# Will this change to a Trainium2 kernel pass its check?

The kernel runs 3 model parts in a row (lintf, moonenc, read2) on the 8 cores of one Trainium2 chip. It is written with Tile and Bass and kept as a source tree under src/, which a build step joins into one file. The check builds it, runs it in the instruction-level simulator with the race detector on, and compares the outputs with a reference. The source before the change passes.

## The change

~~~diff
--- a/src/lintf/program.py
+++ b/src/lintf/program.py
@@ -1,6 +1,7 @@
 from src.common import banks, exchange, warm
 from src.common.names import AF
-from src.lintf import merge, mix, mlp, norm1, project
+from src.lintf import late, merge, mix, mlp, norm1, project
+from src.lintf.config import LATE_WINDOWS
 from src.moonenc import program as moonenc
 from src.moonenc.project import tables
 from src.read2 import fill
@@ -95,7 +96,8 @@
     K.act.preload_act_table(AF.Exp)
     mlp.bias(K)
     mlp.total(K, 0)
-    fill.window(K, WINDOWS["part"])
+    K.pe.wait_ge(K.lm.pa, 2)
+    late.window(K, LATE_WINDOWS[0])
     for p in (1, 2, 3):
         mlp.total(K, p)
 
--- a/src/moonenc/program.py
+++ b/src/moonenc/program.py
@@ -20,7 +20,6 @@
     K.pool.sem_inc(T.vec, 1)
     for e in (K.pe, K.act, K.dve):
         e.wait_ge(T.vec, 6)
-    fill.wait_all(K, K.pe, WINDOWS["part"].stop)
     for l in range(2):
         if l == 0:
             x, moved = lintf_mlp.result(K)
@@ -29,8 +28,7 @@
             normed.centered(K, mlp.result(K), T.dvA, T.poA, C.DV_A)
         project.scaled(K, l)
         if l == 0:
-            late.window(K, LC.LATE_WINDOWS[0])
-            spin(4, 2)
+            spin(4, 5)
         else:
             fill.turns(K, WINDOWS["norm1"])
             spin(2, 1)
--- a/src/order.py
+++ b/src/order.py
@@ -6,10 +6,10 @@
 OWN = ("l.xo", "m.cos", "m.sin")
 REST = (
     ("lm", "land_mix", 16), ("lm", "out_mix", 16), "r.tab0",
-    ("lm", "land_h3", 16), ("lm", "out_h", 64), "r.tab1", "m.wq0", "m.wk0", "m.wv0",
-    ("lm", "land_p3", 16), ("lm", "out_p", 64), "m.wo0", "m.up00", "m.up01", "m.b_up0",
-    ("mm", "land_qkv0", 16), ("mm", "out_qkv0", 32), "m.dn00", "m.dn01", "m.wq1", "m.wk1", "m.wv1",
-    ("mm", "land_mix0", 16), ("mm", "out_mix0", 16), "r.tab2", "r.tab3",
+    ("lm", "land_h3", 16), ("lm", "out_h", 64), "m.wq0", "m.wk0", "m.wv0", "m.up00", "m.up01", "m.b_up0",
+    ("lm", "land_p3", 16), ("lm", "out_p", 64), "m.wo0", "r.tab1",
+    ("mm", "land_qkv0", 16), ("mm", "out_qkv0", 32), "m.dn00", "m.dn01", "r.tab2",
+    ("mm", "land_mix0", 16), ("mm", "out_mix0", 16), "m.wq1", "m.wk1", "m.wv1", "r.tab3",
     ("mm", "peC", 4), "m.wo1", ("mm", "peC", 9), "m.up10", "m.up11", "m.b_up1",
     ("mm", "land_qkv1", 16), ("mm", "out_qkv1", 32), "m.dn10", "m.dn11", "r.g_m", "r.g_out", "r.tab4",
     ("mm", "land_mix1", 16), ("mm", "out_mix1", 16), "r.gate", "r.up", "r.wd", "r.tab5",
--- a/src/read2/config.py
+++ b/src/read2/config.py
@@ -5,15 +5,14 @@
 SLOT = (2, 1, 3, 0, 4, 5)
 _WINDOWS = {
     "h": ((5, "dve"), (6, "dve"), (7, "dve"), (4, "act")),
-    "part": ((5, "act"), (6, "dve"), (3, "act")),
     "mix0": ((2, "dve"),),
     "norm1": ((5, "dve"), (6, "dve")),
     "qkv1": ((7, "act"), (0, "dve"), (1, "act")),
     "v1": ((4, "dve"),),
     "second1": ((7, "act"), (0, "dve")),
-    "h1": ((5, "act"), (7, "dve"), (6, "act"), (4, "dve"), (3, "act")),
+    "h1": ((5, "act"), (7, "dve"), (6, "act"), (4, "dve"), (3, "act"), (2, "dve"), (5, "dve")),
     "pt": ((6, "act"), (7, "dve"), (3, "act"), (2, "dve")),
-    "h2": ((6, "act"), (4, "dve"), (5, "act"), (7, "dve"), (3, "act")),
+    "h2": ((6, "act"), (4, "dve"), (5, "act"), (7, "dve"), (3, "act"), (6, "dve")),
 }
 _BLOCKS = [(g, b) for g in range(6) for b in range(4)]
 UNITS = _BLOCKS[:12] + [(0, 4), (1, 4), (2, 4)] + _BLOCKS[12:16] + [(3, 4)] + _BLOCKS[16:20] + [(4, 4)] + _BLOCKS[20:] + [(5, 4)]
~~~

## Review

The diff moves late.window(K, LATE_WINDOWS[0]) from src/moonenc/program.py to src/lintf/program.py, drops window part and reorders REST in src/order.py. What do lines 80 to 140 of src/lintf/program.py show of the engine order around mlp.total and fill.window of part?

~~~text
$ cat -n src/lintf/program.py | sed -n '80,140p'
80	    fill.window(K, WINDOWS["h"])
81	    fill.wait_all(K, K.pe, WINDOWS["h"].stop)
82	    mlp.up(K, 0)
83	    mlp.up(K, 1)
84	    for i in (0, 1):
85	        mlp.down(K, i)
86	    mlp.send(K, 0)
87	    mlp.up(K, 2)
88	    mlp.up(K, 3)
89	    for i in (2, 3):
90	        mlp.down(K, i)
91	    mlp.send(K, 1)
92	    for i in (4, 5):
93	        mlp.down(K, i)
94	        mlp.send(K, i - 2)
95	    K.act.preload_act_table(AF.Exp)
96	    mlp.bias(K)
97	    mlp.total(K, 0)
98	    fill.window(K, WINDOWS["part"])
99	    for p in (1, 2, 3):
100	        mlp.total(K, p)
~~~

The earlier lines did not show late.window itself. What does src/lintf/late.py read, write and wait for, and on which engines and banks?

~~~text
$ cat -n src/lintf/late.py | sed -n '1,80p'
1	from src.common import banks, exchange, gaps, mm
2	from src.common.names import AF, OP, P
3	from src.lintf import config as C
4	def columns(n):
5	    return slice(C.NEXT + C.LATE_N * n, C.NEXT + C.LATE_N * (n + 1))
6	def window(K, units):
7	    pe, act, dve, L, M = K.pe, K.act, K.dve, K.l, K.lm
8	    for u in units:
9	        i, at = u // 2, columns(u % 2)
10	        for w in gaps.before(C.LATE, u):
11	            by = C.LATE[w][1]
12	            pe.wait_ge(M.bd if by == "dve" else M.ba, gaps.count(C.LATE, w + 1, by))
13	        acc = banks.bank(K.pairs, C.LATE[u][0])[:, : C.LATE_N]
14	        mm.chain(pe, acc, [(L.hid[:, m, i * P : (i + 1) * P], L.wd[:, m, at]) for m in range(4)]).then_inc(M.bp, 1)
15	        if C.LATE[u][1] == "dve":
16	            dve.wait_ge(M.bp, u + 1)
17	            dve.tensor_copy(L.part[:, i, at], acc).then_inc(M.bd, 1)
18	        else:
19	            act.wait_ge(M.bp, u + 1)
20	            act.activation(L.part[:, i, at], acc, AF.Copy).then_inc(M.ba, 1)
21	def send(K, half):
22	    pool, L, M = K.pool, K.l, K.lm
23	    pool.wait_ge(K.mm.land_qkv0, 16)
24	    pool.wait_ge(M.bd, gaps.count(C.LATE, 6 * half + 6, "dve"))
25	    pool.wait_ge(M.ba, gaps.count(C.LATE, 6 * half + 6, "act"))
26	    tiles, at = slice(3 * half, 3 * half + 3), slice(C.NEXT, C.D)
27	    mark = M.land_b1 if half else M.land_b0
28	    exchange.scatter(pool, L.got[:, tiles, at], L.part[:, tiles, at], mark, M.out_b, "R (S r) i c -> S (R r) i c", r=16)
29	def total(K, pair):
30	    pe, dve, L, M, c = K.pe, K.dve, K.l, K.lm, K.c
31	    pe.wait_ge(M.land_b0, 16)
32	    pe.wait_ge(M.land_b1, 16)
33	    row = slice(C.ROW_D, C.ROW_D + 1)
34	    for n in range(2):
35	        at = columns(n)
36	        pairs = [(c.ones[row, :96], c.rows[row, at])] + [(c.pick[:, 80 - 16 * i : 176 - 16 * i], L.got[:, i, at]) for i in range(6)]
37	        acc = banks.bank(K.pairs, 2 * pair + n)[:96, : C.LATE_N]
38	        mm.chain(pe, acc, pairs).then_inc(M.bs, 1)
39	        dve.wait_ge(M.bs, n + 1)
40	        dve.tensor_tensor(L.y[:, at], acc, L.x2[:, at], OP.add).then_inc(M.y, 1)
41	def wait_all(K, engine, units):
42	    engine.wait_ge(K.lm.bd, gaps.count(C.LATE, units, "dve"))
43	    engine.wait_ge(K.lm.ba, gaps.count(C.LATE, units, "act"))
~~~

The earlier lines did not show LATE_WINDOWS. Which turns, banks and engines does src/lintf/config.py list for LATE_WINDOWS[0]?

~~~text
$ cat -n src/lintf/config.py | sed -n '1,80p'
1	D, TILES, KB, EPS = 1024, 6, 8, 1e-5
2	HALF = 384
3	OWN = 96
4	PIECES = ((0, 1), (1, 1), (2, 2), (4, 2))
5	SENDS = ((0, 2), (2, 2), (4, 1), (5, 1))
6	NEXT, LATE_N = 416, 304
7	LATE = ((5, "act"), (7, "act"), (6, "act"), (5, "act"), (7, "dve"), (6, "act"), (5, "dve"), (7, "dve"), (4, "act"), (5, "dve"), (7, "act"), (6, "act"))
8	LATE_WINDOWS = (range(0, 3), range(3, 7), range(7, 10), range(10, 12))
9	G_A, B_A, G_M, B_M = ([4 * j + v for j in range(8)] for v in range(4))
10	B_UP = 48
11	VEC, VEC_UP = 0, 64
12	ROW_O, ROW_D, ROW_QK = 0, 32, 96
~~~

The earlier lines did not show the second program. What does src/moonenc/program.py run around the removed fill.wait_all and the removed late.window, and which waits remain?

~~~text
$ cat -n src/moonenc/program.py | sed -n '1,80p'
1	from src.common import banks, warm
2	from src.lintf import config as LC
3	from src.lintf import late
4	from src.lintf import mlp as lintf_mlp
5	from src.moonenc import attend, mlp, normed, project
6	from src.moonenc import config as C
7	from src.read2 import fill
8	from src.read2.config import WINDOWS
9	def prepare(K):
10	    K.pool.memset(K.m.hM[96:, 3, :], 1.0).then_inc(K.mm.vec, 1)
11	    for n, t in enumerate((K.m.qT, K.m.kT)):
12	        K.pool.wait_ge(K.mm.vec, 3 + n)
13	        K.pool.memset(t[:], 0.0).then_inc(K.mm.vec, 1)
14	def run(K):
15	    M, T = K.m, K.mm
16	    def spin(bank, count):
17	        warm.spin(K.pe, K.c.ident, banks.bank(K.pairs, bank), count)
18	    for n, sends in (("ready", 1), ("mix", 1), ("h", 4)):
19	        K.pool.wait_ge(getattr(K.lm, "out_" + n), 16 * sends)
20	    K.pool.sem_inc(T.vec, 1)
21	    for e in (K.pe, K.act, K.dve):
22	        e.wait_ge(T.vec, 6)
23	    fill.wait_all(K, K.pe, WINDOWS["part"].stop)
24	    for l in range(2):
25	        if l == 0:
26	            x, moved = lintf_mlp.result(K)
27	            normed.centered(K, [(x, (K.lm.sm, 1))], T.dvA, T.poA, 0, moved)
28	        else:
29	            normed.centered(K, mlp.result(K), T.dvA, T.poA, C.DV_A)
30	        project.scaled(K, l)
31	        if l == 0:
32	            late.window(K, LC.LATE_WINDOWS[0])
33	            spin(4, 2)
34	        else:
35	            fill.turns(K, WINDOWS["norm1"])
36	            spin(2, 1)
37	        ready = [(T.dvA, 3)] if l == 0 else [(T.dvA, C.DV_A + 4), (T.acA, C.AC_A + 1)]
38	        normed.turned(K, M.hT, C.GAIN + 2 * l, 0, T.peA, T.acA, l * C.PE_A, *ready)
39	        if l:
40	            mlp.kept(K)
41	        spin(2 if l else 4, 2)
42	        project.sums(K, l)
43	        project.turn_by_position(K, l)
44	        if l == 0:
45	            late.window(K, LC.LATE_WINDOWS[1])
46	            late.send(K, 0)
47	            late.wait_all(K, K.pe, LC.LATE_WINDOWS[1].stop)
48	        else:
49	            fill.free(K)
50	            fill.out(K, WINDOWS["norm1"], "dve")
51	            K.pe.wait_ge(T.acC, C.AC_C)
52	            fill.window(K, WINDOWS["qkv1"])
53	            K.pe.wait_ge(T.acA, project.base_ac(l) + C.AC_A)
54	            fill.window(K, WINDOWS["v1"])
55	            fill.wait_all(K, K.pe, WINDOWS["v1"].stop)
56	        attend.run(K, l)
57	        if l == 0:
58	            late.window(K, LC.LATE_WINDOWS[2])
59	            fill.window(K, WINDOWS["mix0"])
60	            mlp.merge(K, l, lambda: (late.window(K, LC.LATE_WINDOWS[3]), spin(0, 5), fill.wait_all(K, K.pe, WINDOWS["mix0"].stop)))
61	            late.send(K, 1)
62	            late.wait_all(K, K.pe, 12)
63	        else:
64	            late.total(K, 1)
65	            mlp.merge(K, l, lambda: (fill.turns(K, WINDOWS["second1"]), spin(5, 3)))
66	            fill.out(K, WINDOWS["second1"], "act")
67	            fill.out(K, WINDOWS["second1"], "dve")
68	        mlp.hidden(K, l)
69	        fill.wait_all(K, K.pe, WINDOWS["second1" if l else "mix0"].stop)
70	        mlp.second(K, l)
~~~

The earlier lines did not show the filler. Which waits, banks and tiles does src/read2/fill.py use in window, turns and wait_all?

~~~text
$ cat -n src/read2/fill.py | sed -n '1,80p'
1	from src.common import banks, gaps, mm
2	from src.common.names import AF, P
3	from src.common.stream import RING
4	from src.read2 import config as C
5	from src.order import N
6	def wait_all(K, engine, units):
7	    engine.wait_ge(K.rm.fd, gaps.count(C.FILL, units, "dve"))
8	    engine.wait_ge(K.rm.fa, gaps.count(C.FILL, units, "act"))
9	def free(K):
10	    K.pool.wait_ge(K.lm.out_b, 16 * 2)
11	    K.pool.sem_inc(K.mm.vec, 1)
12	    for e in (K.act, K.dve):
13	        e.wait_ge(K.mm.vec, 7)
14	def turns(K, units):
15	    pe, R = K.pe, K.r
16	    for u in units:
17	        g, b = C.UNITS[u]
18	        for w in gaps.before(C.FILL, u):
19	            by = C.FILL[w][1]
20	            pe.wait_ge(K.rm.fd if by == "dve" else K.rm.fa, gaps.count(C.FILL, w + 1, by))
21	        load = N[f"r.tab{g}"]
22	        pe.wait_ge(K.ring[load % RING], 16 * (load // RING + 1))
23	        out = banks.half(K.pairs, C.FILL[u][0])
24	        if b < 4:
25	            pairs = [(out[:, t * P : (t + 1) * P], R.tab[:, g * C.TILES + t, b * P : (b + 1) * P]) for t in range(C.TILES)]
26	        else:
27	            pairs = [(out[64 * (t // 4) : 64 * (t // 4) + 64, (t % 4) * P : (t % 4 + 1) * P], R.tab[:, g * C.TILES + t, 512:]) for t in range(C.TILES)]
28	        mm.turn(pe, K.c.ident, pairs).then_inc(K.rm.fp, 1)
29	def out(K, units, engine):
30	    R = K.r
31	    for u in units:
32	        if C.FILL[u][1] != engine:
33	            continue
34	        g, b = C.UNITS[u]
35	        src = banks.half(K.pairs, C.FILL[u][0])
36	        dst, src = (R.tabT[:, C.SLOT[g], b, :], src) if b < 4 else (R.tab4[:, g, :], src[:, :512])
37	        if engine == "dve":
38	            K.dve.wait_ge(K.rm.fp, u + 1)
39	            K.dve.tensor_copy(dst, src).then_inc(K.rm.fd, 1)
40	        else:
41	            K.act.wait_ge(K.rm.fp, u + 1)
42	            K.act.activation(dst, src, AF.Copy).then_inc(K.rm.fa, 1)
43	def window(K, units):
44	    turns(K, units)
45	    out(K, units, "act")
46	    out(K, units, "dve")
~~~

The lines showed the moved window on banks 5, 7 and 6, fill units renumbered from 4, and loads reordered. Open hazards: banks against mlp.down and mlp.total, L.part bytes, ring counts, waits dropped. Which files does src list?

~~~text
$ wc -l src/*
    1 src/NAME
  206 src/build.py
   24 src/common/arena.py
    7 src/common/banks.py
   35 src/common/consts.py
    6 src/common/exchange.py
    4 src/common/gaps.py
   10 src/common/mm.py
    9 src/common/names.py
   13 src/common/norm.py
    5 src/common/softmax.py
   13 src/common/stream.py
   12 src/common/vectors.py
    6 src/common/warm.py
   12 src/lintf/config.py
   43 src/lintf/late.py
   32 src/lintf/loads.py
   89 src/lintf/merge.py
   94 src/lintf/mix.py
   78 src/lintf/mlp.py
   75 src/lintf/norm1.py
   53 src/lintf/plan.py
  100 src/lintf/program.py
   80 src/lintf/project.py
   12 src/main.py
  103 src/moonenc/attend.py
   13 src/moonenc/config.py
   24 src/moonenc/loads.py
  110 src/moonenc/mlp.py
   64 src/moonenc/normed.py
   52 src/moonenc/plan.py
   70 src/moonenc/program.py
   63 src/moonenc/project.py
   17 src/order.py
   43 src/read2/combine.py
   24 src/read2/config.py
   46 src/read2/fill.py
   16 src/read2/loads.py
  110 src/read2/mlp.py
   61 src/read2/plan.py
   17 src/read2/program.py
  124 src/read2/readout.py
   80 src/schedule.py
 2056 total
~~~

The lines of src/lintf/program.py call mlp.up, mlp.down, mlp.send and mlp.total without showing banks. Which banks and semaphores do they use in src/lintf/mlp.py, and what does pa count?

~~~text
$ cat -n src/lintf/mlp.py | sed -n '1,80p'
1	from src.common import banks, exchange, mm
2	from src.common.names import AF, OP, P
3	from src.common.stream import RING
4	from src.lintf import config as C
5	from src.order import N
6	DOWN = (7, 0, 1)
7	def up(K, p):
8	    pe, act, L, M, c = K.pe, K.act, K.l, K.lm, K.c.cols
9	    i, n = C.PIECES[p]
10	    if p == 0:
11	        for load in (N["l.wu0"], N["l.wu1"]):
12	            pe.wait_ge(K.ring[load % RING], 16 * (load // RING + 1))
13	    pe.wait_ge(getattr(M, f"land_h{p}"), 16)
14	    rows = L.h2A[:, 1024 * i : 1024 * (i + n)].rearrange("p (s i j r) -> p j i s r", s=8, i=n, j=8)
15	    for g in (2 * p, 2 * p + 1):
16	        if g >= 3:
17	            pe.wait_ge(M.hid, 2 * (g - 3) + 2)
18	        acc = banks.bank(K.pairs, 4 + g % 3)
19	        for k in range(2):
20	            m = 2 * (g % 2) + k
21	            out = acc[:, k * n * P : (k + 1) * n * P].rearrange("p (i s r) -> p i s r", i=n, r=16)
22	            last = mm.chain(pe, out, [(L.wu[:, j, :].rearrange("p (c m) -> p m c", m=4)[:, m, :], rows[:, j]) for j in range(8)])
23	        last.then_inc(M.up, 1)
24	        act.wait_ge(K.vec, 5)
25	        act.wait_ge(M.up, g + 1)
26	        for k in range(2):
27	            m = 2 * (g % 2) + k
28	            src = acc[:, k * n * P : (k + 1) * n * P]
29	            act.activation(L.hid[:, m, i * P : (i + n) * P], src, AF.Gelu_apprx_tanh, bias=c[:, C.B_UP + m : C.B_UP + m + 1]).then_inc(M.hid, 1)
30	def down(K, i):
31	    pe, act, dve, L, M = K.pe, K.act, K.dve, K.l, K.lm
32	    if i == 0:
33	        pe.wait_ge(K.ring[N["l.wd"] % RING], 16 * (N["l.wd"] // RING + 1))
34	    pe.wait_ge(M.hid, 4 * sum(first <= i for first, _ in C.PIECES))
35	    if i in (1, 2):
36	        pe.wait_ge(M.ac3, 4 + i)
37	    if i >= 3:
38	        pe.wait_ge(M.pd if i % 2 else M.pa, (i - 3) // 2 + 1)
39	    acc = banks.bank(K.pairs, DOWN[i % 3])[:, : C.NEXT]
40	    mm.chain(pe, acc, [(L.hid[:, m, i * P : (i + 1) * P], L.wd[:, m, : C.NEXT]) for m in range(4)]).then_inc(M.dn, 1)
41	    if i % 2 == 0:
42	        dve.wait_ge(M.dn, i + 1)
43	        dve.tensor_copy(L.part[:, i, : C.NEXT], acc).then_inc(M.pd, 1)
44	    else:
45	        act.wait_ge(M.dn, i + 1)
46	        act.activation(L.part[:, i, : C.NEXT], acc, AF.Copy).then_inc(M.pa, 1)
47	def send(K, p):
48	    pool, L, M = K.pool, K.l, K.lm
49	    i, n = C.SENDS[p]
50	    pool.wait_ge(M.pd, (i + n + 1) // 2)
51	    pool.wait_ge(M.pa, (i + n) // 2)
52	    dst, src = L.got[:, i : i + n, : C.NEXT], L.part[:, i : i + n, : C.NEXT]
53	    exchange.scatter(pool, dst, src, getattr(M, f"land_p{p}"), M.out_p, "R (S r) i c -> S (R r) i c", r=16)
54	def bias(K):
55	    pe, M, c = K.pe, K.lm, K.c
56	    pe.wait_ge(K.ring[N["l.b_mdown"] % RING], 16 * (N["l.b_mdown"] // RING + 1))
57	    pe.wait_ge(M.dv3, 10)
58	    pe.wait_ge(M.ac3, 4)
59	    row = slice(C.ROW_D, C.ROW_D + 1)
60	    pe.wait_ge(M.two, 2)
61	    pairs = [(c.ones[row, :96], c.rows[row, : C.NEXT])] + [(c.ident[:96, :96], x[:]) for x in K.l.x2s]
62	    mm.chain(pe, banks.bank(K.pairs, 2)[:96, : C.NEXT], pairs, stop=False)
63	def total(K, p):
64	    pe, L, M = K.pe, K.l, K.lm
65	    i0, n = C.SENDS[p]
66	    pe.wait_ge(getattr(M, f"land_p{p}"), 16)
67	    last = p == len(C.SENDS) - 1
68	    pairs = [(K.c.pick[:, 80 - 16 * i : 176 - 16 * i], L.got[:, i, : C.NEXT]) for i in range(i0, i0 + n)]
69	    m = mm.chain(pe, banks.bank(K.pairs, 2)[:96, : C.NEXT], pairs, start=False, stop=last)
70	    if last:
71	        m.then_inc(M.sm, 1)
72	def result(K):
73	    act, L, M = K.act, K.l, K.lm
74	    acc = banks.bank(K.pairs, 2)[:96, : C.NEXT]
75	    def moved(semaphore, count):
76	        act.wait_ge(semaphore, count)
77	        act.activation(L.y[:, : C.NEXT], acc, AF.Copy).then_inc(M.y, 1)
78	    return acc, moved
~~~

src/lintf/mlp.py lines 6 to 46 put down on banks 7, 0, 1 with pa counting the odd evacuations, so pa 2 follows bank 7's second use by i=3; hid is waited at 16 before i=4. src/moonenc/program.py calls normed.turned between the two late windows. Which banks, engines and waits do normed.centered and normed.turned use in src/moonenc/normed.py?

~~~text
$ cat -n src/moonenc/normed.py | sed -n '1,64p'
1	from src.common import banks, mm, norm
2	from src.common.names import AF, OP
3	from src.moonenc import config as C
4	def rows(K, x, dv, po, po0, dv0, ready):
5	    dve, pool, M = K.dve, K.pool, K.m
6	    var = M.mv[:, 1:2]
7	    dve.wait_ge(dv, dv0 + 1)
8	    dve.bn_aggr(M.mv[:], M.st[:]).then_inc(dv, 1)
9	    dve.wait_ge(dv, dv0 + 2)
10	    dve.tensor_scalar(var, var, C.EPS, None, OP.add).then_inc(dv, 1)
11	    pool.wait_ge(dv, dv0 + 3)
12	    norm.inverse(pool, M.rstd[:], var, K.c.half[: C.OWN]).then_inc(po, 1)
13	    dve.wait_ge(*ready)
14	    dve.wait_ge(po, po0 + 1)
15	    norm.center(dve, M.xh[:], x, M.mv[:, 0:1], M.rstd[:]).then_inc(dv, 1)
16	def centered(K, parts, dv, po, dv0, moved=None):
17	    dve, act, pool, M = K.dve, K.act, K.pool, K.m
18	    mean, var, two = M.mv[:, 0:1], M.mv[:, 1:2], len(parts) > 1
19	    for n, (x, ready) in enumerate(parts):
20	        dve.wait_ge(*ready)
21	        last = norm.moments(dve, M.st[:, n : n + 1], x, x.shape[-1])
22	    last.then_inc(dv, 1)
23	    dve.wait_ge(dv, dv0 + 1)
24	    dve.bn_aggr(M.mv[:], M.st[:, : len(parts)]).then_inc(dv, 1)
25	    dve.wait_ge(dv, dv0 + 2)
26	    x, width = parts[0][0], parts[0][0].shape[-1]
27	    if moved:
28	        moved(dv, dv0 + 1)
29	        dve.wait_ge(K.lm.y, 1)
30	        x = M.x0
31	    if two:
32	        dve.tensor_scalar(M.nmean[:], mean, -1.0, None, OP.mult).then_inc(dv, 1)
33	        act.wait_ge(dv, dv0 + 3)
34	        act.activation(M.xh[:, width:], parts[1][0], AF.Identity, bias=M.nmean[:]).then_inc(K.mm.acA, 1)
35	    dve.tensor_scalar(M.xh[:, :width], x, mean, None, OP.subtract).then_inc(dv, 1)
36	    if not two:
37	        dve.tensor_scalar(M.nmean[:], mean, -1.0, None, OP.mult).then_inc(dv, 1)
38	    dve.tensor_scalar(var, var, C.EPS, None, OP.add).then_inc(dv, 1)
39	    pool.wait_ge(dv, dv0 + 5)
40	    norm.inverse(pool, M.rstd[:], var, K.c.half[: C.OWN]).then_inc(po, 1)
41	def turned(K, out, gain, pair, pe, ac, pe0, *ready):
42	    x = K.m.xh[:].rearrange("p (c b) -> p b c", b=4)
43	    for semaphore, count in ready:
44	        K.pe.wait_ge(semaphore, count)
45	    dv = ready[0][0]
46	    for n in range(2):
47	        bank = banks.half(K.pairs, 2 * pair + n)
48	        pairs = [(bank[: C.KP, b * C.OWN : (b + 1) * C.OWN], x[:, 2 * n + b, :]) for b in range(2)]
49	        mm.turn(K.pe, K.c.ident, pairs).then_inc(pe, 1)
50	    for n, engine, mark in ((0, K.dve, dv), (1, K.act, ac)):
51	        bank = banks.half(K.pairs, 2 * pair + n)
52	        engine.wait_ge(pe, pe0 + n + 1)
53	        for b in range(2):
54	            src, dst = bank[: C.KP, b * C.OWN : (b + 1) * C.OWN], out[: C.KP, 2 * n + b, :]
55	            at = gain + 4 * (2 * n + b)
56	            g = K.c.cols[: C.KP, at : at + 1]
57	            if n == 0:
58	                K.dve.tensor_scalar(dst, src, g, None, OP.mult).then_inc(mark, 1)
59	            else:
60	                K.act.activation(dst, src, AF.Copy, scale=g).then_inc(mark, 1)
61	ORDER = (0, 2, 1, 3)
62	def wait_block(K, b, dv, ac):
63	    (semaphore, count), n = (dv, b) if b < 2 else (ac, b - 2)
64	    K.pe.wait_ge(semaphore, count + n + 1)
~~~

The fill of bank 2 in mix0 reads r.tab1, as before, and m.up00 loads earlier. Which banks, loads and waits does src/moonenc/mlp.py use around merge and hidden?

~~~text
$ cat -n src/moonenc/mlp.py | sed -n '1,80p'
1	from src.common import banks, mm, norm, warm
2	from src.common.names import AF, OP, P
3	from src.common.stream import RING
4	from src.moonenc import config as C
5	from src.moonenc import normed
6	from src.order import N
7	def wait_load(K, name):
8	    n = N["m." + name]
9	    K.pe.wait_ge(K.ring[n % RING], 16 * (n // RING + 1))
10	def in_two(K, n, *ready):
11	    pool, M, T = K.pool, K.m, K.mm
12	    hi, lo = M.xs[2 * n : 2 * n + 2]
13	    for semaphore, count in ready:
14	        pool.wait_ge(semaphore, count)
15	    pool.tensor_copy(hi[:], M.x[:]).then_inc(T.poC, 1)
16	    pool.wait_ge(T.poC, 2 + 2 * n)
17	    pool.tensor_tensor(lo[:], M.x[:], hi[:], OP.subtract).then_inc(T.poC, 1)
18	def opened(K, n):
19	    K.pe.wait_ge(K.mm.poC, 3 + 2 * n)
20	    return [(K.c.ident[: C.OWN, : C.OWN], x) for x in K.m.xs[2 * n : 2 * n + 2]]
21	def halves(K, pair):
22	    return [(slice(n * C.HALF, (n + 1) * C.HALF), banks.bank(K.pairs, k)[: C.OWN, : C.HALF]) for n, k in enumerate(pair)]
23	def merge(K, l, meanwhile):
24	    pe, act, dve, M, T = K.pe, K.act, K.dve, K.m, K.mm
25	    pe0, ac0, dv0 = l * C.PE_C, l * C.AC_C, l * C.DV_C
26	    sums = halves(K, C.PROJ)
27	    pe.wait_ge(K.lm.y, 3 if l else 1)
28	    opening = opened(K, 1) if l else [(K.c.ident[: C.OWN, : C.OWN], M.x0)]
29	    for at, acc in sums:
30	        mm.chain(pe, acc, [(one, x[:, at]) for one, x in opening], stop=False)
31	    pe.wait_ge(T.land_mix[l], 16)
32	    x = M.mixA[:].rearrange("p s e -> p (s e)").rearrange("p (c b) -> p b c", b=4)
33	    for n in range(2):
34	        out = banks.half(K.pairs, 6 * n)
35	        mm.turn(pe, K.c.ident, [(out[: C.KP, b * C.OWN : (b + 1) * C.OWN], x[:, 2 * n + b, :]) for b in range(2)]).then_inc(T.peC, 1)
36	    for n, engine in enumerate((dve, act)):
37	        src, dst = banks.half(K.pairs, 6 * n)[: C.KP, : 2 * C.OWN], M.mT[:, 2 * n : 2 * n + 2, :].rearrange("p b t -> p (b t)")
38	        engine.wait_ge(T.peC, pe0 + n + 1)
39	        if n == 0:
40	            dve.tensor_copy(dst, src).then_inc(T.dvC, 1)
41	        else:
42	            act.activation(dst, src, AF.Copy).then_inc(T.acC, 1)
43	    wait_load(K, f"wo{l}")
44	    pe.wait_ge(T.dvC, dv0 + 1)
45	    pe.wait_ge(T.acC, ac0 + 1)
46	    for n, (at, acc) in enumerate(sums):
47	        mm.chain(pe, acc, [(M.mT[:, b, :], M.w["o"][:, b, at]) for b in range(C.KB)], start=False).then_inc(T.peC, 1)
48	        dve.wait_ge(T.peC, pe0 + 3 + n)
49	        norm.moments(dve, M.st[:, n : n + 1], acc, C.HALF).then_inc(T.dvC, 1)
50	        act.wait_ge(T.dvC, dv0 + 2 + n)
51	        moved = act.activation(M.x[:, at], acc, AF.Copy)
52	    moved.then_inc(T.acC, 1)
53	    meanwhile()
54	    normed.rows(K, M.x[:], T.dvC, T.poC, l * C.PO_C, dv0 + 2, (T.acC, ac0 + 2))
55	    if l == 0:
56	        in_two(K, 0, (T.acC, ac0 + 2))
57	    normed.turned(K, M.hM, C.GAIN + 2 * l + 1, 1, T.peC, T.acC, pe0 + 4, (T.dvC, dv0 + 6))
58	def hidden(K, l):
59	    pe, act, M, T = K.pe, K.act, K.m, K.mm
60	    for name in (f"up{l}0", f"up{l}1", f"b_up{l}"):
61	        wait_load(K, name)
62	    warm.spin(pe, K.c.ident, banks.bank(K.pairs, 6), 2)
63	    m = 0
64	    for g, count in enumerate(C.UP):
65	        acc = banks.bank(K.pairs, 4 + g)
66	        for n in range(count):
67	            for b in normed.ORDER:
68	                if m + n == 0:
69	                    normed.wait_block(K, b, (T.dvC, l * C.DV_C + 6), (T.acC, l * C.AC_C + 2))
70	                k = C.KP + (b == C.KB - 1)
71	                w = M.up[:k, b, :].rearrange("p (c m) -> p m c", m=C.HB)[:, m + n, :]
72	                out = acc[:, n * C.OWN : (n + 1) * C.OWN]
73	                last = pe.matmul(out, w, M.hM[:k, b, :], start=b == 0, stop=b == 3, skip_group_check=True)
74	        last.then_inc(T.peC, 1)
75	        act.wait_ge(T.peC, l * C.PE_C + 7 + g)
76	        dst = M.hid[:, m : m + count, :].rearrange("p m t -> p (m t)")
77	        act.activation(dst, acc[:, : count * C.OWN], AF.Gelu_apprx_tanh).then_inc(T.acC, 1)
78	        m += count
79	    act.preload_act_table(AF.Exp)
80	def second(K, l):
~~~

Windows h1, pt and h2 grow or shift in number, and bank 2 is new in window h1. Which banks and waits does src/read2/mlp.py use?

~~~text
$ cat -n src/read2/mlp.py | sed -n '1,80p'
1	from src.common import banks, exchange, mm, norm
2	from src.common.names import AF, OP
3	from src.common.stream import RING
4	from src.read2 import config as C
5	from src.order import N
6	def wait_load(K, engine, name):
7	    n = N["r." + name]
8	    engine.wait_ge(K.ring[n % RING], 16 * (n // RING + 1))
9	def inverse_rms(K, first, second, dv0):
10	    dve, pool, R, T = K.dve, K.pool, K.r, K.rm
11	    mean, var = R.mv[:, 0:1], R.mv[:, 1:2]
12	    for n, part in enumerate((first, second)):
13	        last = norm.moments(dve, R.st[:, n : n + 1], part, part.shape[-1])
14	    last.then_inc(T.dv, 1)
15	    dve.wait_ge(T.dv, dv0 + 1)
16	    dve.bn_aggr(R.mv[:], R.st[:]).then_inc(T.dv, 1)
17	    dve.wait_ge(T.dv, dv0 + 2)
18	    dve.scalar_tensor_tensor(R.ms[:], mean, mean, var, OP.mult, OP.add).then_inc(T.dv, 1)
19	    dve.wait_ge(T.dv, dv0 + 3)
20	    dve.tensor_scalar(R.ms[:], R.ms[:], C.EPS, None, OP.add).then_inc(T.dv, 1)
21	    pool.wait_ge(T.dv, dv0 + 4)
22	    norm.inverse(pool, R.rstd[:], R.ms[:], K.c.half[: C.OWN]).then_inc(T.po, 1)
23	def enter(K):
24	    dve, pool, R, T = K.dve, K.pool, K.r, K.rm
25	    wait_load(K, dve, "g_m")
26	    for n, parts in enumerate((((0, 208, 0), (C.WIDE, C.D, 0)), ((208, C.WIDE, 208),))):
27	        dve.wait_ge(K.mm.dvC, 17 + n)
28	        for a, b, first in parts:
29	            last = dve.tensor_tensor(R.h1[:, a:b], R.y[:, first : first + b - a], R.gain[:, 0, a:b], OP.mult)
30	    last.then_inc(T.dv, 1)
31	    pool.wait_ge(T.dv, 1)
32	    exchange.gather(pool, R.h1A[:], R.h1[:], T.land_h1, T.sent, "R r c -> S (R r) c")
33	    inverse_rms(K, R.y, R.y[:, : C.EXTRA], 1)
34	    dve.wait_ge(T.po, 1)
35	    dve.tensor_scalar(R.rs[:, 0:1], R.rstd[:], 0.5, None, OP.mult)
36	    dve.tensor_scalar(R.rs[:, 1:2], R.rstd[:], R.rstd[:], 0.5, OP.mult, OP.mult).then_inc(T.dv, 1)
37	    pool.wait_ge(T.dv, 6)
38	    exchange.gather(pool, R.rsA[:], R.rs[:], T.land_rs, T.sent, "R r c -> S (R r) c")
39	def hidden(K):
40	    pe, act, dve, R, T = K.pe, K.act, K.dve, K.r, K.rm
41	    x = R.h1A[:].rearrange("p (c b) -> p b c", b=C.KB)
42	    pe.wait_ge(T.land_h1, 16)
43	    turned = [banks.half(K.pairs, n)[: C.KP, :384] for n in range(2)]
44	    for n in range(2):
45	        mm.turn(pe, K.c.ident, [(turned[n][:, b * 128 : (b + 1) * 128], x[:, 3 * n + b, :]) for b in range(3)]).then_inc(T.pe, 1)
46	    dve.wait_ge(T.pe, 1)
47	    dve.tensor_copy(R.hT[:, 0:3, :].rearrange("p b t -> p (b t)"), turned[0]).then_inc(T.dv, 1)
48	    act.wait_ge(T.pe, 2)
49	    act.activation(R.hT[:, 3:6, :].rearrange("p b t -> p (b t)"), turned[1], AF.Copy).then_inc(T.ac, 1)
50	    for n in ("gate", "up"):
51	        wait_load(K, pe, n)
52	    pe.wait_ge(T.dv, 7)
53	    pe.wait_ge(T.ac, 1)
54	    acc = banks.bank(K.pairs, 2)
55	    mm.chain(pe, acc[:, : 2 * C.HID], [(R.hT[:, b, :], R.gu[:, b, :]) for b in range(C.KB)]).then_inc(T.pe, 1)
56	    for e in (act, dve):
57	        e.wait_ge(T.land_rs, 16)
58	    act.wait_ge(T.pe, 3)
59	    act.activation(R.th[:], acc[:, : C.HID], AF.Tanh, scale=R.rsA[:, 0:1]).then_inc(T.ac, 1)
60	    dve.wait_ge(T.ac, 2)
61	    dve.scalar_tensor_tensor(R.th[:], R.th[:], 1.0, acc[:, : C.HID], OP.add, OP.mult).then_inc(T.dv, 1)
62	    dve.wait_ge(T.dv, 8)
63	    dve.scalar_tensor_tensor(R.hid[:], R.th[:], R.rsA[:, 1:2], acc[:, C.HID : 2 * C.HID], OP.mult, OP.mult).then_inc(T.dv, 1)
64	def partial(K):
65	    pe, act, dve, pool, R, T = K.pe, K.act, K.dve, K.pool, K.r, K.rm
66	    out = banks.half(K.pairs, 3)[: C.KP, :256]
67	    hid = R.hid[:].rearrange("p (c m) -> p m c", m=2)
68	    pe.wait_ge(T.dv, 9)
69	    mm.turn(pe, K.c.ident, [(out[:, m * 128 : (m + 1) * 128], hid[:, m, :]) for m in range(2)]).then_inc(T.pe, 1)
70	    dve.wait_ge(T.pe, 4)
71	    dve.tensor_copy(R.hidT[:].rearrange("p m t -> p (m t)"), out).then_inc(T.dv, 1)
72	    wait_load(K, pe, "wd")
73	    pe.wait_ge(T.dv, 10)
74	    for n in range(2):
75	        at = slice(n * C.HALF, (n + 1) * C.HALF)
76	        acc = banks.bank(K.pairs, 4 + n)[:, : C.HALF]
77	        mm.chain(pe, acc, [(R.hidT[:, m, :], R.wd[:, m, at]) for m in range(2)]).then_inc(T.pe, 1)
78	        if n == 0:
79	            dve.wait_ge(T.pe, 5)
80	            dve.tensor_copy(R.part[:, at], acc).then_inc(T.dv, 1)
~~~

Lines 39 to 80 of src/read2/mlp.py use banks 0 to 5, with bank 2 for gate and up. Windows h1, pt and h2 remain: where does src/read2/program.py place them?

~~~text
$ cat -n src/read2/program.py | sed -n '1,17p'
1	from src.common import banks, warm
2	from src.read2 import combine, fill, mlp, readout
3	from src.read2.config import WINDOWS
4	def enter(K):
5	    mlp.enter(K)
6	    fill.window(K, WINDOWS["h1"])
7	    mlp.hidden(K)
8	    warm.spin(K.pe, K.c.ident, banks.bank(K.pairs, 3), 2)
9	    mlp.partial(K)
10	    fill.window(K, WINDOWS["pt"])
11	    mlp.residual(K)
12	    mlp.total(K)
13	    fill.window(K, WINDOWS["h2"])
14	def leave(K):
15	    readout.run(K)
16	    combine.mixer(K)
17	    combine.result(K)
~~~

src/read2/fill.py line 18 looks only inside FILL, so unit 18 on bank 2 gains no wait for PROJ or for the layer-one output banks of the second program. Do these hold bank 2?

~~~text
$ cat -n src/moonenc/config.py | sed -n '1,13p'
1	D, HEADS, E, TILES, OWN, EPS = 416, 8, 52, 6, 96, 1e-5
2	KB, KP, HB = 4, 104, 13
3	HID = 1664
4	SCALE = 0.138675049
5	UP = (5, 5, 3)
6	ON_ACT = (1, 4)
7	GAIN, VEC = 32, 32
8	ROW = 64
9	PE_A, AC_A, DV_A, PO_A = 5, 5, 13, 3
10	PE_B, AC_B, DV_B = 4, 1, 5
11	PE_C, AC_C, DV_C, PO_C = 11, 8, 8, 5
12	HALF = 208
13	PROJ, SECOND = (1, 3), ((7, 4), (0, 1))
~~~

src/moonenc/config.py line 13 puts SECOND[1] on 0 and 1, PROJ on 1 and 3, so bank 2 is in neither. Attend's banks were not read and stay open. Does the changed kernel pass the check?

## Verdict

1. The change moves late units 0 to 2 before mlp.total(1), deletes the part window, renumbers fill units and reorders loads.
2. Late banks 5, 7, 6: previously fill.wait_all and the T.vec wait stood ahead. Now down(4) waits for hid 16, covering banks 5 and 6 and L.hid; pa 2 covers bank 7, which down(3) evacuates on ACT.
3. L.part: units 0 to 2 write tiles 0 and 1 above column 416. Send 0 reads columns below it; total(0) waits for land_p0. Send 1 takes tiles 2 and 3.
4. Loads: wq1 still follows out_qkv0, later than before. tab1 follows out_p, before mix0 needs it; tab2 and tab3 precede their units. Ring numbers come from N.
5. Fill: counts 4, 1, 2, 3, 1, 2, 7, 4, 6 still total 30. The first tab4 write, unit 12, follows fill.free.
6. The weightiest risk is bank 2 in h1. SECOND[1] is 0 and 1, PROJ is 1 and 3. wait_block in hidden orders the earlier bank 2 read. Afterwards read2 hidden waits for dv 7, which follows the h1 copies on DVE. Reused banks 5 and 6 wait through gaps.before for the copy of the earlier unit, whose own wait in out is for an earlier PE turn, so no cycle arises.
7. Open: attend was not read; the mix0 window's bank and place are unchanged, so it likely holds.

Forecast: passes.

## The check

~~~text
tile_stack_lintf_moonenc_read2.py: 41 modules, 1891 lines
Relative error of output 0 in the simulator: 3.094e-03
Relative error of output 1 in the simulator: 3.559e-03
Relative error of output 2 in the simulator: 9.280e-03
1 passed
~~~

## What the pass rests on

The changed kernel passed, with attend still unread. The count pa 2 is the wait the moved window adds; src/lintf/mlp.py lines 37 and 38 give down(4) pa 1 and down(5) pd 2. Without the new wait, does the check report a data race on bank 7?

The wait for pa 2 guards bank 7. down(3) writes it and ACT copies it to L.part, raising pa to 2. Late unit 1 then writes bank 7 on PE, and gaps.before gives it no wait, since it is the first LATE unit there. In mlp.py, down(4) waits for pa 1 and down(5) for pd 2; send 0, behind land_p0, waits for pa 1. Without the wait nothing read orders the ACT read before the PE write, so a data race should be reported.

~~~diff
--- a/src/lintf/program.py
+++ b/src/lintf/program.py
@@ -96,7 +96,6 @@
     K.act.preload_act_table(AF.Exp)
     mlp.bias(K)
     mlp.total(K, 0)
-    K.pe.wait_ge(K.lm.pa, 2)
     late.window(K, LATE_WINDOWS[0])
     for p in (1, 2, 3):
         mlp.total(K, p)
~~~

A data race: the race detector likely raises RaceCondition on PSUM bank 7, the second half of pair3, between the ACT copy of down(3) and the PE matmul of late unit 1.

~~~text
tile_stack_lintf_moonenc_read2.py: 41 modules, 1890 lines
E   concourse.bass_interp.WorkerRaceCondition: Worker process crashed during simulation: 7 (exit code 1)
E   Worker 7 raised bass_rust.PsumBankConflict: PSUM bank conflict (core 6): PE WRITE(pair3) and the earlier Activation READ(pair3) both use PSUM bank 7, partitions 0-31, and nothing orders them: the earlier instruction is Activation instruction #71 and engine PE is only synchronized with Activation instructions through #70. Two engines may not access one 2048-byte PSUM bank within the same 32-partition quadrant at the same time, reads included and whether or not their bytes overlap (here partitions 0-127 on Activation and 0-127 on PE): the bank is one single-ported RAM per partition and the hardware does not arbitrate. On trn2 the NEFF runs to completion and NRT reports TRAINIUM_NC_ERROR_TYPE_PSUM_COLLISION (NRT_EXEC_COMPLETED_WITH_ERR, code 1004), a colliding read can return corrupted data and a colliding Activation or DVE write is mostly dropped; measured for every pairing of a PE write, an Activation read or write and a DVE read or write in one block, clean across quadrants and across banks. Order the two with a semaphore wait, or put them on different banks. (neuron-cc's schedul
E   Prior Instruction I-1221 : ACT Activation wait:S[l_dn]>=4 out=[dt.bfloat16@timed_kernel/l_part_119_set+3072:[[6144, 128], [1, 416]]] in=[dt.float32@pair3_set+512:[[1024, 128], [1, 416]], 0, 1, 0] func=ActivationFunctionType.Copy  update:S[l_pa]++1 layer=timed_kernel
E   Current Instruction I-1264 :  PE Matmult out=[dt.float32@pair3_set+512:[[1024, 128], [1, 304]]] in=[dt.bfloat16@timed_kernel/l_wd_114_set+720:[[4096, 128], [1, 304]], dt.bfloat16@timed_kernel/l_hid_118_set:[[3072, 128], [1, 128]]] start_tensor_calc=True stop_tensor_calc=False tile_size=(128, 128) tile_position=(0, 0)  layer=timed_kernel
E   Prior READ AP: PhysicalAccessPattern(ap=[[1024, 128], [1, 416]], offset=512, dtype=dt.float32, dynamic_ap_info=None, memref='pair3', memsetref='pair3_set', shape_register=None, bass_ap=None)
E   Current WRITE AP: PhysicalAccessPattern(ap=[[1024, 128], [1, 304]], offset=512, dtype=dt.float32, dynamic_ap_info=None, memref='pair3', memsetref='pair3_set', shape_register=None, bass_ap=None)
E   Prior Instruction Traceback:
E     File "test_sim_stack_lintf_moonenc_read2.py", line 1161, in test_tile_stack_lintf_moonenc_read2
E       _rtest()
E     File "test_sim_stack_lintf_moonenc_read2.py", line 867, in test_tile_stack_lintf_moonenc_read2
E       _ret = tile_stack_lintf_moonenc_read2_kernel(tc, ins, outs)
E     File "src/main.py:12, in tile_stack_lintf_moonenc_read2_kernel
E       schedule__run(tc, ins, outs)
E     File "src/schedule.py:63, in schedule__run
E       lintf_program__run(K)
E     File "src/lintf/program.py:91, in lintf_program__run
E       lintf_mlp__down(K, i)
E     File "src/lintf/mlp.py:46, in lintf_mlp__down
E       act.activation(L.part[:, i, : lintf_config__NEXT], acc, common_names__AF.Copy).then_inc(M.pa, 1)
E   Current Instruction Traceback:
E     File "test_sim_stack_lintf_moonenc_read2.py", line 1161, in test_tile_stack_lintf_moonenc_read2
E       _rtest()
E     File "test_sim_stack_lintf_moonenc_read2.py", line 867, in test_tile_stack_lintf_moonenc_read2
E       _ret = tile_stack_lintf_moonenc_read2_kernel(tc, ins, outs)
E     File "src/main.py:12, in tile_stack_lintf_moonenc_read2_kernel
E       schedule__run(tc, ins, outs)
E     File "src/schedule.py:63, in schedule__run
E       lintf_program__run(K)
E     File "src/lintf/program.py:99, in lintf_program__run
E       lintf_late__window(K, lintf_config__LATE_WINDOWS[0])
E     File "src/lintf/late.py:14, in lintf_late__window
E       common_mm__chain(pe, acc, [(L.hid[:, m, i * common_names__P : (i + 1) * common_names__P], L.wd[:, m, at]) for m in range(4)]).then_inc(M.bp, 1)
E     File "src/common/mm.py:4, in common_mm__chain
E       last = pe.matmul(out, lhsT, rhs, start=start and n == 0, stop=stop and n == len(pairs) - 1, skip_group_check=True)
1 failed
~~~

## Why

In src/lintf/program.py the change puts K.pe.wait_ge(K.lm.pa, 2) before late.window. In src/lintf/mlp.py, down(3) fills bank 7, and ACT copies it into L.part, raising pa to 2; late unit 1 in src/lintf/late.py then writes bank 7 from PE. With the wait the check passed; with that line alone removed, worker 7 raised PsumBankConflict between this copy and this matmul: PE was synchronized with Activation through #70, and the copy was #71. The runs do not isolate the load order, the renumbered fill units or bank 2 in window h1.

In these runs, PE's reuse of bank 7 after down(3) held where a wait placed it after ACT's read, and failed where PE was synchronized only through the Activation instruction before that read.

Read before the verdict: src/lintf/program.py:80-140, src/lintf/late.py:1-80, src/lintf/config.py:1-80, src/moonenc/program.py:1-80, src/read2/fill.py:1-80, src/lintf/mlp.py:1-80, src/moonenc/normed.py:1-64, src/moonenc/mlp.py:1-80, src/read2/mlp.py:1-80, src/read2/program.py:1-17, src/moonenc/config.py:1-13.
